# Will this change to a Trainium2 kernel pass its check?

The kernel runs 3 model parts in a row (mamba780, stable3, mt5d) on the 8 cores of one Trainium2 chip. It is written with Tile and Bass and kept as a source tree under src/, which a build step joins into one file. The check builds it, runs it in the instruction-level simulator with the race detector on, and compares the outputs with a reference. The source before the change passes.

## The change

~~~diff
--- a/src/common/arena.py
+++ b/src/common/arena.py
@@ -4,7 +4,7 @@
 KB = 1024
 BANK = 2 * KB
 LIMIT = 212_800
-SIZES = {"keys": 60 * KB, "vals": 60 * KB + 128, "proj": 37 * KB + 512, "inbox": 32_960, "fixed": 18 * KB}
+SIZES = {"keys": 60 * KB, "vals": 60 * KB + 128, "proj": 37 * KB + 512, "inbox": 25 * KB, "fixed": 20 * KB}
 REGIONS = {name: sum(list(SIZES.values())[:i]) for i, name in enumerate(SIZES)}
 assert sum(SIZES.values()) <= LIMIT
 FRAMES = {
@@ -24,6 +24,7 @@
     "stable.tail": ("keys", 48_640),
     "mt5.weights": ("keys", 0),
     "outbox": ("keys", 51_200),
+    "mt5.memory": ("keys", 53_760),
     "mt5.work": ("vals", 0),
 }
 class Frame:
--- a/src/common/banks.py
+++ b/src/common/banks.py
@@ -5,8 +5,8 @@
     "link": (1,), "val": (0,), "mix": (2,), "part": (0, 1, 5, 7), "squares": (3,), "y0": (2,),
     "turn": (6, 7, 3, 4), "s_hT": (0, 5, 1), "project": (2,), "windows": (3, 4, 7, 6), "scores": (5, 0, 1),
     "by_sequence": (3,), "spread": (0, 7, 5), "values": (4, 2), "y1_a": (1,), "y1_r": (7,), "y1_rows": (7,),
-    "gains": (5,), "memT": (5, 6), "mem_keys": (5, 6), "mem_values": (5, 6), "mem_turn": (1,), "stats": (0,),
-    "a_qkv": (1, 2, 3), "a_score": (1, 2), "a_turn": (0,), "mixed": (4, 7), "mixed_turn": (3,), "back": (3, 4),
+    "gains": (5,), "memT": (5, 6), "mem_keys": (5, 6), "mem_values": (5, 6), "mem_turn": (1,), "stats": (0,), "a_col": (7,), "c_col": (0,),
+    "a_qkv": (1, 2, 3), "a_score": (1, 2), "a_turn": (0,), "mixed": (4,), "back": (3, 4),
     "c_q": (5,), "c_score": (1, 6), "c_turn": (5, 0), "gate_up": (1, 2), "down": (2,),
 }
 
--- a/src/common/softmax.py
+++ b/src/common/softmax.py
@@ -6,12 +6,15 @@
         self.top, self.low, self.total, self.inv = (frame.tile(f"{name}_{t}", [rows, groups], F4) for t in ("top", "low", "total", "inv"))
         self.prob = frame.tile(name + "_prob", [rows, groups, n], BF)
     def peak(self, g, score):
+        self.k.nc.vector.tensor_reduce(self.top[:, g : g + 1], score, AX.X, OP.max)
+    def lower(self, g):
         one = slice(g, g + 1)
-        self.k.nc.vector.tensor_reduce(self.top[:, one], score, AX.X, OP.max)
         self.k.nc.vector.tensor_scalar(self.low[:, one], self.top[:, one], self.minus, None, OP.mult)
     def exp(self, g, score):
         one = slice(g, g + 1)
         self.k.nc.scalar.activation(self.prob[:, g, :], score, FN.Exp, bias=self.low[:, one], scale=self.scale, accum_out=self.total[:, one])
-    def invert(self):
-        self.k.nc.vector.reciprocal(self.inv[:], self.total[:])
+    def norm(self, g):
+        one = slice(g, g + 1)
+        self.k.nc.vector.reciprocal(self.inv[:, one], self.total[:, one])
+        self.k.nc.vector.tensor_scalar(self.prob[:, g, :], self.prob[:, g, :], self.inv[:, one], None, OP.mult)
 
--- a/src/main.py
+++ b/src/main.py
@@ -4,7 +4,7 @@
 ALL = ("core_a", "core_b", "hbm")
 BY_COLUMN = ("mamba780_w_z", "mamba780_w_dt", "stable3_w_q", "stable3_w_k", "stable3_w_v", "mt5d_w_gate", "mt5d_w_up")
 BY_ENTRY = ("mamba780_dt_bias", "mamba780_a_log", "mamba780_skip", "mamba780_g_o")
-BY_ROW = ("mamba780_w_o", "mt5d_mem")
+BY_ROW = ("mamba780_w_o",)
 BY_HEAD = ("stable3_k_past", "stable3_v_past")
 def input_shard_spec():
     spec = {name: (None, ALL) for name in BY_COLUMN}
--- a/src/mamba780/load.py
+++ b/src/mamba780/load.py
@@ -10,9 +10,8 @@
     act.dma_start(out=m.g_a[:], in_=ins["mamba780_g_a"].rearrange("(p j) -> p j", j=KT))
     act.dma_start(out=m.w_dt[:], in_=ins["mamba780_w_dt"].rearrange("(p j) n -> p j n", j=KT))
     state = ins["mamba780_w_u"].rearrange("(p j) n -> p j n", j=KT)[:, 0:FIRST_ROWS, WIDE:]
+    m.dt_bias, m.a_log = (row_to_all(k, m.work, n, ins["mamba780_" + n], BF, queue=act) for n in ("dt_bias", "a_log"))
     act.dma_start(out=m.w_state[0][:], in_=state)
-    m.mem = m.work.tile("mem", list(ins["mt5d_mem"].shape), BF)
-    act.dma_start(out=m.mem[:], in_=ins["mt5d_mem"][:, :])
 def load_weights(k, m):
     ins = k.ins
     wu = ins["mamba780_w_u"].rearrange("(p j) n -> p j n", j=KT)
@@ -25,13 +24,11 @@
         (m.w_o, pieces(m.w_o[:], ins["mamba780_w_o"].rearrange("(c p) n -> p c n", p=P), 1)),
     )
 def load_small(k, m):
-    act, pool, ins, w = k.nc.scalar, k.nc.gpsimd, k.ins, m.work
+    act, ins, w = k.nc.scalar, k.ins, m.work
     m.taps_own = w.tile("taps_own", [TAPS, OWN], BF)
     m.taps_state = w.tile("taps_state", [TAPS, NU * P - OWN], BF)
     act.dma_start(out=m.taps_state[:], in_=ins["mamba780_taps"][:, WIDE:])
     m.g_o = w.tile("g_o", [NCH, P], BF)
     act.dma_start(out=m.g_o[:], in_=ins["mamba780_g_o"].rearrange("(c p) -> c p", p=P))
-    m.a_log = row_to_all(k, w, "a_log", ins["mamba780_a_log"], BF)
-    m.dt_bias = row_to_all(k, w, "dt_bias", ins["mamba780_dt_bias"], BF)
-    m.skip = row_to_all(k, w, "skip", ins["mamba780_skip"], BF)
+    m.skip = row_to_all(k, w, "skip", ins["mamba780_skip"], BF, queue=act)
 
--- a/src/mt5d/attend.py
+++ b/src/mt5d/attend.py
@@ -3,7 +3,7 @@
 from src.common.softmax import Softmax
 from src.common.types import BF, F4, FN, OP, P
 from src.mt5d.config import B, HE, MEM, NK, NM, OWN_HEADS, SCALE
-from src.mt5d.norm import column, stats
+from src.mt5d.norm import HALVES, Stats
 HEADS = [slice(h * HE, (h + 1) * HE) for h in range(OWN_HEADS)]
 def project_back(k, d, name, every, w_o, x):
     nc, w = k.nc, d.work
@@ -25,70 +25,80 @@
 def mask(k, d):
     k.nc.gpsimd.memset(d.mask[:], 0.0)
     select(k.nc, d.mask[:], OP.is_ge, MASKED, 1, -1)
-def weigh_values(k, d, soft, pT, v, msg, name):
-    nc = k.nc
-    banks = [k.bank("mixed", [B, HE], F4, h) for h in range(OWN_HEADS)]
+def weigh_values(k, pT, v, msg):
+    ps = k.bank("mixed", [P, B], F4)
     for h, part in enumerate(HEADS):
-        chain(nc, banks[h][:], ((p, v[c][:, part]) for c, p in enumerate(pT[h])))
-    soft.invert()
-    mix = d.work.tile(name + "_mix", [B, P], BF)
-    for h, part in enumerate(HEADS):
-        nc.vector.tensor_scalar(mix[:, part], banks[h][:], soft.inv[:, h : h + 1], None, OP.mult)
-    back = k.bank("mixed_turn", [P, B], BF)
-    flip(k, back[:], mix[:])
-    nc.vector.tensor_copy(msg[:], back[:])
+        chain(k.nc, ps[part, :], ((v[c][:, part], p) for c, p in enumerate(pT[h])))
+    k.nc.vector.tensor_copy(msg[:], ps[:])
 def self_attend(k, d, x, msg, gap):
     nc, w = k.nc, d.work
     xg, sq = w.tile("a_xg", [P, NK, B], BF), w.tile("a_sq", [P, NK, B], BF)
-    nc.vector.tensor_tensor(xg[:], x, d.gain[:, 0:NK].unsqueeze(2).to_broadcast([P, NK, B]), OP.mult)
-    nc.scalar.activation(sq[:], x, FN.Square)
     qps, kps, vps = k.bank("a_qkv", [P, B], F4, 0), k.bank("a_qkv", [P, B], F4, 1), k.bank("a_qkv", [B, P], F4, 2)
-    rstd = stats(k, d, "a", sq)
+    row, col = Stats(k, d, "a", sq), Stats(k, d, "a_col", sq, column=True)
+    for half, part in enumerate(HALVES):
+        nc.scalar.activation(sq[:, part, :], x[:, part, :], FN.Square)
+        gain = d.gain[:, 0:NK][:, part].unsqueeze(2).to_broadcast([P, NK // 2, B])
+        nc.vector.tensor_tensor(xg[:, part, :], x[:, part, :], gain, OP.mult)
+        row.add(half)
+    rstd = row.rstd()
     chain(nc, qps[:], ((d.w_q[:, j, :], xg[:, j, :]) for j in range(NK)))
     chain(nc, kps[:], ((d.w_k[:, j, :], xg[:, j, :]) for j in range(NK)))
-    chain(nc, vps[:], ((xg[:, j, :], d.w_v[:, j, :]) for j in range(NK)))
-    rcol = column(k, d, "a", sq)
+    value = [(xg[:, j, :], d.w_v[:, j, :]) for j in range(NK)]
+    chain(nc, vps[:], value[HALVES[0]], last=False)
     qT, kT, v = w.tile("a_q", [P, B], BF), w.tile("a_k", [P, B], BF), w.tile("a_v", [B, P], BF)
     nc.vector.tensor_tensor(qT[:], qps[:], rstd[:], OP.mult)
     nc.vector.tensor_tensor(kT[:], kps[:], rstd[:], OP.mult)
     score = w.tile("a_score", [B, OWN_HEADS, B], F4)
     soft = Softmax(k, w, "a", B, OWN_HEADS, B, 1.0)
+    banks = [k.bank("a_score", [B, B], F4, h) for h in range(OWN_HEADS)]
     for h, part in enumerate(HEADS):
-        ps = k.bank("a_score", [B, B], F4, h)
-        nc.tensor.matmul(ps[:], lhsT=qT[part, :], rhs=kT[part, :], start=True, stop=True)
-        nc.vector.scalar_tensor_tensor(score[:, h, :], ps[:], SCALE, d.mask[:], OP.mult, OP.add)
+        nc.tensor.matmul(banks[h][:], lhsT=qT[part, :], rhs=kT[part, :], start=True, stop=True)
+    chain(nc, vps[:], value[HALVES[1]], first=False)
+    for half in range(2):
+        col.add(half)
+    rcol = col.rstd()
+    for h in range(OWN_HEADS):
+        nc.vector.scalar_tensor_tensor(score[:, h, :], banks[h][:], SCALE, d.mask[:], OP.mult, OP.add)
         soft.peak(h, score[:, h, :])
+        soft.lower(h)
         soft.exp(h, score[:, h, :])
     nc.vector.tensor_scalar(v[:], vps[:], rcol[:], None, OP.mult)
     gap()
     pps, pT = k.bank("a_turn", [B, OWN_HEADS, B], BF), w.tile("a_pT", [B, OWN_HEADS, B], BF)
     for h in range(OWN_HEADS):
+        soft.norm(h)
         flip(k, pps[:, h, :], soft.prob[:, h, :])
     nc.scalar.copy(pT[:], pps[:])
-    weigh_values(k, d, soft, [[pT[:, h, :]] for h in range(OWN_HEADS)], [v[:]], msg, "a")
+    weigh_values(k, [[pT[:, h, :]] for h in range(OWN_HEADS)], [v[:]], msg)
 def cross_attend(k, d, xb, sq, msg, between):
     nc, w = k.nc, d.work
-    qps = k.bank("c_q", [P, B], F4)
-    chain(nc, qps[:], ((d.w_cq[:, j, :], xb[:, j, :]) for j in range(NK)))
+    qps, col = k.bank("c_q", [P, B], F4), Stats(k, d, "c_col", sq, column=True)
+    for half, part in enumerate(HALVES):
+        chain(nc, qps[:], ((d.w_cq[:, j, :], xb[:, j, :]) for j in range(NK)[part]), first=half == 0, last=half == 1)
+        col.add(half)
     qT = w.tile("c_q", [P, B], BF)
     nc.vector.tensor_copy(qT[:], qps[:])
-    rcol = column(k, d, "c", sq)
+    rcol = col.rstd()
     plus, minus = w.tile("c_plus", [B, 1], F4), w.tile("c_minus", [B, 1], F4)
-    nc.vector.tensor_scalar(minus[:], rcol[:], -SCALE, None, OP.mult)
-    nc.vector.tensor_scalar(plus[:], rcol[:], SCALE, None, OP.mult)
     soft = Softmax(k, w, "c", B, OWN_HEADS, MEM, (plus, minus))
     for h, part in enumerate(HEADS):
         ps = k.bank("c_score", [B, MEM], F4, h)
         for at, n in ((0, 512), (512, MEM - 512)):
             nc.tensor.matmul(ps[:, at : at + n], lhsT=qT[part, :], rhs=d.kT[part, at : at + n], start=True, stop=True)
         soft.peak(h, ps[:])
+        if h == 0:
+            nc.vector.tensor_scalar(minus[:], rcol[:], -SCALE, None, OP.mult)
+            nc.vector.tensor_scalar(plus[:], rcol[:], SCALE, None, OP.mult)
+        soft.lower(h)
         soft.exp(h, ps[:])
-    between()
     pT = w.tile("c_pT", [P, OWN_HEADS, NM, B], BF)
     for h in range(OWN_HEADS):
+        soft.norm(h)
+        if h == 0:
+            between()
         pps = k.bank("c_turn", [P, NM, B], BF, h)
         for c in range(NM):
             flip(k, pps[:, c, :], soft.prob[:, h, c * P : (c + 1) * P])
-        nc.vector.tensor_copy(pT[:, h, :, :], pps[:])
-    weigh_values(k, d, soft, [[pT[:, h, c, :] for c in range(NM)] for h in range(OWN_HEADS)], [d.v[:, c, :] for c in range(NM)], msg, "c")
+        (nc.vector.tensor_copy if h else nc.scalar.copy)(pT[:, h, :, :], pps[:])
+    weigh_values(k, [[pT[:, h, c, :] for c in range(NM)] for h in range(OWN_HEADS)], [d.v[:, c, :] for c in range(NM)], msg)
 
--- a/src/mt5d/config.py
+++ b/src/mt5d/config.py
@@ -5,7 +5,6 @@
 HEAD_CORES = 6
 MEM = 640
 NM = MEM // 128
-OWN_MEM = MEM // 8
 HID = 2048
 OWN_HID = HID // 8
 NH = OWN_HID // 128
--- a/src/mt5d/ffn.py
+++ b/src/mt5d/ffn.py
@@ -2,21 +2,24 @@
 from src.common.pe import chain
 from src.common.types import BF, CORES, F4, FN, OP, P
 from src.mt5d.config import B, GELU_A, GELU_B, NH, NK
-from src.mt5d.norm import stats
+from src.mt5d.norm import HALVES, Stats
 def hidden(k, d, xb, sq, msg, between):
     nc, w = k.nc, d.work
     wide = [P, NH, B]
     xg = w.tile("f_xg", [P, NK, B], BF)
-    for part in (slice(0, 3), slice(3, NK)):
-        gain = d.gain[:, 2 * NK : 3 * NK][:, part].unsqueeze(2).to_broadcast([P, 3, B])
+    ps, stats = [k.bank("gate_up", wide, F4, i) for i in range(2)], Stats(k, d, "m", sq)
+    for t in ps:
+        nc.tensor.matmul(t[:].rearrange("p c b -> p (c b)"), lhsT=k.consts.ident[:], rhs=k.consts.zero[:, 0 : NH * B], start=True, stop=False)
+    for half, part in enumerate(HALVES):
+        gain = d.gain[:, 2 * NK : 3 * NK][:, part].unsqueeze(2).to_broadcast([P, NK // 2, B])
         nc.vector.tensor_tensor(xg[:, part, :], xb[:, part, :], gain, OP.mult)
-    ps = [k.bank("gate_up", wide, F4, i) for i in range(2)]
-    for i, wt in enumerate((d.w_gate, d.w_up)):
-        for c in range(NH):
-            chain(nc, ps[i][:, c, :], ((wt[:, j, c * P : (c + 1) * P], xg[:, j, :]) for j in range(NK)))
-        if i == 0:
-            rstd = stats(k, d, "m", sq)
+        stats.add(half)
+        if half == 1:
+            rstd = stats.rstd()
             between()
+        for i, wt in enumerate((d.w_gate, d.w_up)):
+            for c in range(NH):
+                chain(nc, ps[i][:, c, :], ((wt[:, j, c * P : (c + 1) * P], xg[:, j, :]) for j in range(NK)[part]), first=False, last=half == 1 and c == NH - 1)
     rows = rstd[:].unsqueeze(1).to_broadcast(wide)
     g, u, a, t = (w.tile("f_" + n, wide, F4) for n in "guat")
     nc.vector.tensor_tensor(g[:], ps[0][:], rows, OP.mult)
--- a/src/mt5d/memory.py
+++ b/src/mt5d/memory.py
@@ -1,21 +1,23 @@
 from src.common.pe import chain, flip
-from src.common.types import BF, CORES, F4, P
-from src.mt5d.config import NK, NM, OWN_MEM
-CUT = 6
-def share(k, mem, msg):
-    ps = k.bank("memT", [P, NK, OWN_MEM], BF)
+from src.common.types import BF, F4, P
+from src.mt5d.config import MEM, NK, NM
+BANKS = ((0, 512), (512, MEM - 512))
+def turn(k, d):
     for j in range(NK):
-        flip(k, ps[:, j, :], mem[:, j * P : (j + 1) * P])
-    k.nc.scalar.copy(msg[:], ps[:])
-def project(k, memT, w, out, bank):
-    for i, (a, b) in enumerate(((0, CUT), (CUT, CORES))):
-        ps = k.bank(bank, [P, b - a, OWN_MEM], F4, i)
-        chain(k.nc, ps[:], ((w[:, j, :], memT[:, a:b, j, :]) for j in range(NK)))
-        k.nc.vector.tensor_copy(out[:, a * OWN_MEM : b * OWN_MEM], ps[:].rearrange("p r n -> p (r n)"))
-def keys(k, d, memT):
-    project(k, memT, d.w_ck, d.kT, "mem_keys")
-def values(k, d, memT):
-    project(k, memT, d.w_cv, d.vT, "mem_values")
+        ps = k.bank("memT", [P, NM, P], BF, j)
+        for c in range(NM):
+            flip(k, ps[:, c, :], d.mem[:, c, j * P : (j + 1) * P])
+        (k.nc.vector.tensor_copy if j % 2 else k.nc.scalar.copy)(d.memT[:, j, :], ps[:].rearrange("p c n -> p (c n)"))
+def project(k, d, w, out, stage, banks=(0, 1)):
+    for i in banks:
+        at, n = BANKS[i]
+        ps = k.bank(stage, [P, n], F4, i)
+        chain(k.nc, ps[:], ((w[:, j, :], d.memT[:, j, at : at + n]) for j in range(NK)))
+        k.nc.vector.tensor_copy(out[:, at : at + n], ps[:])
+def keys(k, d, banks):
+    project(k, d, d.w_ck, d.kT, "mem_keys", banks)
+def values(k, d):
+    project(k, d, d.w_cv, d.vT, "mem_values")
     ps = k.bank("mem_turn", [P, NM, P], BF)
     for c in range(NM):
         flip(k, ps[:, c, :], d.vT[:, c * P : (c + 1) * P])
--- a/src/mt5d/norm.py
+++ b/src/mt5d/norm.py
@@ -1,17 +1,16 @@
 from src.common.norms import rsqrt_mean
 from src.common.pe import chain
-from src.common.types import F4, FN, P
+from src.common.types import F4, P
 from src.mt5d.config import B, D, EPS, NK
-def squares(k, sq, x):
-    for g in range(2):
-        part = slice(3 * g, 3 * g + 3)
-        k.nc.scalar.activation(sq[:, part, :], x[:, part, :], FN.Square)
-def stats(k, d, name, sq):
-    ps = k.bank("stats", [P, B], F4)
-    chain(k.nc, ps[:], ((k.consts.ones[:], sq[:, j, :]) for j in range(NK)))
-    return rsqrt_mean(k, d.work, name, ps[:], D, EPS)
-def column(k, d, name, sq):
-    ps = k.bank("stats", [B, 1], F4)
-    chain(k.nc, ps[:], ((sq[:, j, :], k.consts.ones[:, 0:1]) for j in range(NK)))
-    return rsqrt_mean(k, d.work, name + "_col", ps[:], D, EPS)
+HALVES = (slice(0, NK // 2), slice(NK // 2, NK))
+class Stats:
+    def __init__(self, k, d, name, sq, column=False):
+        self.k, self.d, self.name, self.sq, self.column = k, d, name, sq, column
+        self.ps = k.bank(name, [B, 1], F4) if column else k.bank("stats", [P, B], F4)
+    def add(self, half):
+        ones, blocks = self.k.consts.ones, range(NK)[HALVES[half]]
+        pairs = [(self.sq[:, j, :], ones[:, 0:1]) if self.column else (ones[:], self.sq[:, j, :]) for j in blocks]
+        chain(self.k.nc, self.ps[:], pairs, first=half == 0, last=half == 1)
+    def rstd(self):
+        return rsqrt_mean(self.k, self.d.work, self.name, self.ps[:], D, EPS)
 
--- a/src/mt5d/plan.py
+++ b/src/mt5d/plan.py
@@ -10,9 +10,11 @@
     d.w_o, d.w_co = (f.tile("d_w_" + n, [P, NK, D], BF) for n in ("o", "co"))
     d.w_gate, d.w_up = (f.tile("d_w_" + n, [P, NK, OWN_HID], BF) for n in ("gate", "up"))
     d.w_down = f.tile("d_w_down", [P, HID // P, P], BF)
-    d.tiles = {n: getattr(d, n) for n in ("w_ck", "w_cv", "w_q", "w_k", "w_v", "w_cq", "w_o", "w_co", "w_gate", "w_up", "w_down")}
+    d.mem = f.tile("d_mem", [P, NM, D], BF)
+    d.tiles = {n: getattr(d, n) for n in ("mem", "w_ck", "w_cv", "w_q", "w_k", "w_v", "w_cq", "w_o", "w_co", "w_gate", "w_up", "w_down")}
     d.kT, d.vT = (f.tile(n, [P, MEM], BF) for n in ("d_kT", "d_vT"))
     d.v = f.tile("d_v", [P, NM, P], BF)
+    d.memT = k.arena.frame("mt5.memory").tile("d_memT", [P, NK, MEM], BF)
     return d
 def plan_work(k, d):
     d.work = k.arena.frame("mt5.work")
--- a/src/schedule.py
+++ b/src/schedule.py
@@ -28,10 +28,9 @@
     "cross": ((P, dc.B), BF, False),
     "hidden": ((P, dc.NH * dc.B), BF, False),
     "y2": ((dc.B, P), BF, False),
-    "memT": ((P, dc.NK, dc.OWN_MEM), BF, False),
 }
 def run(k, stack):
-    k.x = x = Exchange(k, stack, MESSAGES, ("mix", "y0", "memT"))
+    k.x = x = Exchange(k, stack, MESSAGES, ("mix", "y0"))
     stack.enter_context(k.tc.manual_schedule(engines={ENG.PE, ENG.DVE, ENG.Activation, ENG.SP}))
     m, s = m_plan(k), s_plan.plan(k)
     switch(k, LOGS)
@@ -46,7 +45,6 @@
     s_norm.weights(k, s)
     soft.masks(k, s)
     mamba(k, m, x)
-    memory.share(k, m.mem, x.mine["memT"])
     s_plan.plan_cache(k, s)
     s_load.load_keys(k, s, 0, 8)
     s_load.load_weights(k, s, (1, 2))
@@ -113,7 +111,7 @@
         values.values(k, s, i, x.mine[f"heads{i}"])
         x.gather(f"heads{i}")
     k.stream.hold(x.ready(f"heads{i}"))
-    k.stream.load(*d_load.parts(k, d, "w_q", "w_k", "w_v", "w_ck"))
+    k.stream.load(*d_load.parts(k, d, "mem", "w_q", "w_k", "w_v", "w_ck"))
     return d
 def decoder(k, s, d, x):
     d_load.load_small(k, d)
@@ -126,29 +124,31 @@
         s_out.out_a(k, s, i, got)
     k.nc.vector.tensor_copy(x.mine["y1a"][:], s.a_ps[:])
     y1 = x.gather("y1a")
-    memT = x.gather("memT")
+    memory.turn(k, d)
     every = s_out.join(k, d.work, heads, x.cc.last_trigger)
     k.stream.hold(x.mark("y1a"))
-    k.stream.load(*d_load.parts(k, d, "w_cv", "w_o", "w_cq"))
+    k.stream.load(*d_load.parts(k, d, "w_o", "w_cv", "w_cq"))
     x0 = y1[:, 0 : dc.NK, :]
-    attend.self_attend(k, d, x0, x.mine["self"], lambda: memory.keys(k, d, memT))
+    attend.self_attend(k, d, x0, x.mine["self"], lambda: memory.keys(k, d, (1,)))
     mixed = x.gather("self")
-    k.stream.hold(x.mark("self"))
+    k.stream.hold(x.ready("self"))
     k.stream.load(*d_load.parts(k, d, "w_co"), *s_load.parts_out(k, s, 0), *d_load.parts(k, d, "w_gate", "w_up"))
-    memory.values(k, d, memT)
+    memory.keys(k, d, (0,))
+    memory.values(k, d)
     d_load.fold(k, d, 1, (d.w_cq,))
     x1, x1b, sq, keep = attend.project_back(k, d, "a", mixed, d.w_o, x0)
     attend.cross_attend(k, d, x1b, sq, x.mine["cross"], keep)
     mixed = x.gather("cross")
-    s_out.out_r(k, s, every, 0)
-    k.stream.hold(x.mark("cross"))
-    k.stream.load(*d_load.parts(k, d, "w_down"), *s_load.parts_out(k, s, 1))
+    warm(k, 8)
+    k.stream.hold(x.ready("cross"))
+    k.stream.load(*s_load.parts_out(k, s, 1), *d_load.parts(k, d, "w_down"))
     x2, x2b, sq, keep = attend.project_back(k, d, "c", mixed, d.w_co, x1)
     ffn.hidden(k, d, x2b, sq, x.mine["hidden"], lambda: switch(k, TANH))
     hid = x.gather("hidden")
     keep()
     ffn.residual(k, d, x2)
-    s_out.out_r(k, s, every, 1)
+    for half in range(2):
+        s_out.out_r(k, s, every, half)
     k.nc.scalar.copy(x.mine["y1r"][:], s.r_ps[:])
     seen = x.mark("hidden")
     s_norm.store(k, s, seen)
~~~

## Review

The diff shrinks the inbox region, grows fixed, and adds the frame mt5.memory at offset 53760 of keys. How does src/common/arena.py place frames, and which frames share bytes with the new one?

~~~text
$ cat -n src/common/arena.py | sed -n '1,75p'
1	from math import prod
2	from src.common.banks import PLAN
3	from src.common.types import SIZE
4	KB = 1024
5	BANK = 2 * KB
6	LIMIT = 212_800
7	SIZES = {"keys": 60 * KB, "vals": 60 * KB + 128, "proj": 37 * KB + 512, "inbox": 32_960, "fixed": 18 * KB}
8	REGIONS = {name: sum(list(SIZES.values())[:i]) for i, name in enumerate(SIZES)}
9	assert sum(SIZES.values()) <= LIMIT
10	FRAMES = {
11	    "fixed": ("fixed", 0),
12	    "inbox": ("inbox", 0),
13	    "mamba.front": ("keys", 0),
14	    "mamba.back": ("vals", 0),
15	    "stable.weights": ("proj", 0),
16	    "stable.keys": ("keys", 0),
17	    "stable.early": ("vals", 53_760),
18	    "stable.spent": ("inbox", 0),
19	    "stable.scores": ("proj", 0),
20	    "stable.vals": ("vals", 0),
21	    "stable.w_oR": ("proj", 25_600),
22	    "stable.w_oA": ("proj", 12_800),
23	    "stable.probs": ("proj", 6_144),
24	    "stable.tail": ("keys", 48_640),
25	    "mt5.weights": ("keys", 0),
26	    "outbox": ("keys", 51_200),
27	    "mt5.work": ("vals", 0),
28	}
29	class Frame:
30	    def __init__(self, arena, name, skip):
31	        self.arena, self.name = arena, name
32	        region, first = FRAMES[name]
33	        self.base, self.size = REGIONS[region], SIZES[region]
34	        self.top = first + skip
35	    def tile(self, name, shape, dtype):
36	        at = self.top
37	        self.top += -(-prod(shape[1:]) * SIZE[dtype] // 32) * 32
38	        assert self.top <= self.size, f"frame {self.name}: {name} ends at {self.top} of {self.size}"
39	        return self.arena.sbuf.tile(shape, dtype, name=name, offset=self.base + at)
40	class Arena:
41	    def __init__(self, tc, stack):
42	        self.sbuf = stack.enter_context(tc.sbuf_pool(name="arena", bufs=1))
43	        self.psum = stack.enter_context(tc.psum_pool(name="banks", bufs=1))
44	    def frame(self, name, skip=0):
45	        return Frame(self, name, skip)
46	    def bank(self, stage, shape, dtype, n=0):
47	        number = PLAN[stage][n % len(PLAN[stage])]
48	        return self.psum.tile(shape, dtype, name=f"ps_{stage}", offset=number * BANK)
~~~

The placement is a bump from a fixed first offset, line 38 checking the region end but no other frame; outbox at 51200 and stable.tail at 48640 lie in keys near mt5.memory at 53760. From the plan.py hunk: how many bytes do the mt5.weights tiles take, and with what skip?

~~~text
$ cat -n src/mt5d/plan.py | sed -n '1,40p'
1	from src.common.types import BF, F4, P
2	from src.mt5d.config import B, D, HEAD_CORES, HID, MEM, NK, NM, OWN_HID
3	class Decoder:
4	    pass
5	def plan(k):
6	    d = Decoder()
7	    d.mine = k.pid % HEAD_CORES
8	    f = k.arena.frame("mt5.weights")
9	    d.w_ck, d.w_cv, d.w_q, d.w_k, d.w_v, d.w_cq = (f.tile("d_w_" + n, [P, NK, P], BF) for n in ("ck", "cv", "q", "k", "v", "cq"))
10	    d.w_o, d.w_co = (f.tile("d_w_" + n, [P, NK, D], BF) for n in ("o", "co"))
11	    d.w_gate, d.w_up = (f.tile("d_w_" + n, [P, NK, OWN_HID], BF) for n in ("gate", "up"))
12	    d.w_down = f.tile("d_w_down", [P, HID // P, P], BF)
13	    d.tiles = {n: getattr(d, n) for n in ("w_ck", "w_cv", "w_q", "w_k", "w_v", "w_cq", "w_o", "w_co", "w_gate", "w_up", "w_down")}
14	    d.kT, d.vT = (f.tile(n, [P, MEM], BF) for n in ("d_kT", "d_vT"))
15	    d.v = f.tile("d_v", [P, NM, P], BF)
16	    return d
17	def plan_work(k, d):
18	    d.work = k.arena.frame("mt5.work")
19	    d.mask = d.work.tile("a_mask", [B, B], F4)
~~~

The arena lines gave the first offsets in keys of outbox, stable.tail and mt5.memory, not their ends. From the src/schedule.py hunk: which phases order the messages?

~~~text
$ cat -n src/schedule.py | sed -n '1,80p'
1	from src.common.consts import Consts
2	from src.common.exchange import Exchange
3	from src.common.pe import warm
4	from src.common.tables import LOGS, TANH, switch
5	from src.common.types import BF, CORES, ENG, F4, P
6	from src.mamba780 import config as mc
7	from src.mamba780 import conv, decay, mix, norm, out, project, small
8	from src.mamba780 import load as m_load
9	from src.mamba780.plan import plan as m_plan
10	from src.mt5d import attend, ffn, memory
11	from src.mt5d import config as dc
12	from src.mt5d import load as d_load
13	from src.mt5d import plan as d_plan
14	from src.stable3 import config as sc
15	from src.stable3 import keys, scores, soft, values
16	from src.stable3 import load as s_load
17	from src.stable3 import norm as s_norm
18	from src.stable3 import out as s_out
19	from src.stable3 import plan as s_plan
20	from src.stable3 import project as s_project
21	MESSAGES = {
22	    "mix": ((mc.T, CORES, mc.MIX), F4, True),
23	    "y0": ((mc.T, mc.MSG), F4, False),
24	    **{f"heads{i}": ((sc.E, sc.OWN_HEADS, sc.TWO * (b - a)), BF, False) for i, (a, b) in enumerate(sc.PARTS)},
25	    "y1a": ((P, sc.B), BF, False),
26	    "y1r": ((sc.B, sc.COLS_R), BF, False),
27	    "self": ((P, dc.B), BF, False),
28	    "cross": ((P, dc.B), BF, False),
29	    "hidden": ((P, dc.NH * dc.B), BF, False),
30	    "y2": ((dc.B, P), BF, False),
31	    "memT": ((P, dc.NK, dc.OWN_MEM), BF, False),
32	}
33	def run(k, stack):
34	    k.x = x = Exchange(k, stack, MESSAGES, ("mix", "y0", "memT"))
35	    stack.enter_context(k.tc.manual_schedule(engines={ENG.PE, ENG.DVE, ENG.Activation, ENG.SP}))
36	    m, s = m_plan(k), s_plan.plan(k)
37	    switch(k, LOGS)
38	    scores.prepare(k, s)
39	    m_load.load_first(k, m)
40	    m_load.load_small(k, m)
41	    m_load.load_weights(k, m)
42	    s_load.load_weights(k, s, (0,))
43	    k.consts = Consts(k)
44	    decay.triangles(k, m)
45	    s_load.load_small(k, s)
46	    s_norm.weights(k, s)
47	    soft.masks(k, s)
48	    mamba(k, m, x)
49	    memory.share(k, m.mem, x.mine["memT"])
50	    s_plan.plan_cache(k, s)
51	    s_load.load_keys(k, s, 0, 8)
52	    s_load.load_weights(k, s, (1, 2))
53	    keys.turn(k, s, range(2))
54	    out.out(k, m, x.got["mix"], x.mine["y0"])
55	    y0 = x.gather("y0")
56	    s_plan.plan_vals(k, s, 7)
57	    s_load.load_vals(k, s, 0)
58	    keys.turn(k, s, range(2, 8))
59	    warm(k, 6)
60	    d = stable(k, s, x, y0)
61	    decoder(k, s, d, x)
62	    x.finish()
63	def mamba(k, m, x):
64	    warm(k, 8)
65	    norm.norm(k, m)
66	    project.project_dt(k, m)
67	    small.columns(k, m)
68	    decay.steps_begin(k, m)
69	    k.nc.vector.memset(m.uT[:, :, 0 : mc.TAPS - 1], 0.0)
70	    small.diagonals(k, m, (0, 1, 2))
71	    project.project_u(k, m, (0, 1, 2), k.nc.vector.tensor_copy)
72	    small.diagonals(k, m, (3, 4))
73	    decay.steps_end(k, m)
74	    project.project_u(k, m, (3, 4), k.nc.scalar.copy)
75	    conv.conv(k, m, (0, 1, 2))
76	    conv.conv(k, m, (3, 4))
77	    decay.fade(k, m)
78	    small.diagonal_skip(k, m)
79	    mix.values(k, m)
80	    mix.link(k, m)
~~~

The tiles of mt5.weights now run 37888 (through w_down), 45568 (mem), 48128 (kT, vT) and 49408 (v), past the 48640 where stable.tail begins; before, v ended at 41728. schedule.py's first 80 lines give no tail. Where are stable.tail, outbox, inbox, fixed and every other frame opened, and with what skip?

~~~text
$ grep -rnE '\.frame\(|Frame\(|tail|plan_tail|\.bank\(' src
src/stable3/soft.py:5:    nc, w = k.nc, s.tail
src/stable3/soft.py:25:    nc, w = k.nc, s.tail
src/stable3/soft.py:35:        ps = k.bank("spread", [P, VLO, g1 - g0], F4, i)
src/stable3/norm.py:30:    banks = [k.bank("s_hT", [P, 4, T], BF, g) for g in range(3)]
src/stable3/values.py:5:    s.v_new = s.tail.tile("v_new", [B, OWN_HEADS, P], BF)
src/stable3/values.py:22:    ps = k.bank("values", [P, g1 - g0, TWO, OWN_HEADS], F4, part)
src/stable3/project.py:10:        s.proj_ps = k.bank("project", [B, OWN], F4)
src/stable3/plan.py:9:    proj, early = k.arena.frame("stable.weights"), k.arena.frame("stable.early")
src/stable3/plan.py:11:    s.spent = k.arena.frame("stable.spent")
src/stable3/plan.py:21:    s.val_frame = k.arena.frame("stable.vals")
src/stable3/plan.py:23:    s.keys = [k.arena.frame("stable.keys", skip=SLOT * (n - 1 - i)).tile(f"keys{i}", [P, KEY_CHUNK * SLO * E], BF) for i in range(n)]
src/stable3/plan.py:30:    s.tail = k.arena.frame("stable.tail")
src/stable3/plan.py:31:    s.s_sb = k.arena.frame("stable.scores").tile("s_sb", [P, PAIRS, UNITS * OWN_HEADS], F4)
src/stable3/plan.py:32:    f = k.arena.frame("stable.probs")
src/stable3/plan.py:34:    f = k.arena.frame("stable.w_oR")
src/stable3/plan.py:36:    s.w_oA = k.arena.frame("stable.w_oA").tile("s_w_oA", [E, HEADS, COLS_A], BF)
src/stable3/scores.py:22:    banks = [k.bank("windows", [P, 2, OWN_HEADS, PAIRS], F4, n) for n in range(rounds)]
src/stable3/scores.py:41:    s.score_ps = [k.bank("scores", [P, PER, UNITS * OWN_HEADS], F4, g) for g in range(BANKS)]
src/stable3/scores.py:70:    ps = k.bank("by_sequence", [B, OWN_HEADS, BANK // SIZE[F4]], F4)
src/stable3/out.py:7:    s.a_ps = k.bank("y1_a", [COLS_A, B], F4)
src/stable3/out.py:22:        s.r_ps = k.bank("y1_r", [B, COLS_R], F4)
src/stable3/out.py:30:        ps = k.bank("y1_rows", [B, 4, P], BF)
src/stable3/keys.py:13:    banks = [k.bank("turn", [P, BLOCKS, P], BF, n) for n in range(BANKS)]
src/mamba780/mix.py:6:    ps = k.bank("link", [P, T], F4)
src/mamba780/mix.py:11:    vt = k.bank("val", [T, NCH, P], BF)
src/mamba780/mix.py:18:    pm = k.bank("mix", [P, NCH, T], F4)
src/mamba780/mix.py:29:    banks = [k.bank("part", [T, 2, COLS], F4, g) for g in range(4)]
src/mamba780/mix.py:36:    ss = k.bank("squares", [T, 1], F4)
src/mamba780/norm.py:19:        ps = k.bank("hT", [P, 4, T], BF, g)
src/mamba780/decay.py:40:        ps = k.bank("fade", [P, 3, T], F4, g)
src/mamba780/project.py:5:    m.dt_ps = k.bank("dt", [T, OWN_HEADS], F4)
src/mamba780/project.py:8:    ps = k.bank("u_val" if 0 in blocks else "u_state", [P, len(blocks), T], F4)
src/mamba780/project.py:18:        m.z = k.bank("z", [P, NCH, T], F4)
src/mamba780/small.py:6:    ps = k.bank("cols", [P, NU * TAPS + NCH + 1], BF)
src/mamba780/plan.py:7:    f, b = k.arena.frame("mamba.front"), k.arena.frame("mamba.back")
src/mamba780/conv.py:8:    ps = k.bank("conv_val" if 0 in blocks else "conv_state", [P, len(blocks), T], F4)
src/mamba780/out.py:11:    py = k.bank("y0", [T, COLS], F4)
src/schedule.py:95:    x.open(k.arena.frame("outbox"))
src/common/kern.py:9:        self.fixed = self.arena.frame("fixed")
src/common/kern.py:11:        return self.arena.bank(stage, shape, dtype, n)
(63 lines in all)
~~~

The frame search and the arena lines concern placement; the order of the phases after line 80 is still unseen. In src/schedule.py, when are the stable tiles planned and last used, and when do the memory load, memory.turn and memory.values run in the decoder?

~~~text
$ cat -n src/schedule.py | sed -n '81,160p'
81	    project.project_z(k, m, (0, 1, 2))
82	    conv.gate(k, m)
83	    switch(k, LOGS)
84	    mix.mix(k, m, x.mine["mix"])
85	    x.trade("mix")
86	def stable(k, s, x, y0):
87	    vec, act = k.nc.vector.tensor_copy, k.nc.scalar.copy
88	    s_norm.norm(k, s, y0)
89	    s_project.project(k, s, 0)
90	    s_norm.rows(k, s, y0)
91	    scores.begin(k, s)
92	    s_project.queries(k, s)
93	    scores.queries(k, s)
94	    s_plan.plan_late(k, s)
95	    x.open(k.arena.frame("outbox"))
96	    new_key = [lambda i=i: s_project.project(k, s, 1, slice(i, i + 1)) for i in range(len(s_norm.ORDER))]
97	    new_key[0]()
98	    scores.scores(k, s, new_key[1:], lambda: s_project.keep(k, s, 1, vec), [*s.w[1], s.hT, s.proj_ps, s.kv])
99	    s_project.new_scores(k, s)
100	    s_plan.plan_vals(k, s, 1)
101	    values.clear(k, s)
102	    s_load.load_vals(k, s, 7)
103	    k.stream.load(*s_load.parts_out(k, s, "a"))
104	    d = d_plan.plan(k)
105	    scores.by_sequence(k, s)
106	    s_project.project(k, s, 2)
107	    s_out.begin_a(k, s)
108	    soft.weigh(k, s)
109	    soft.spread(k, s)
110	    s_project.keep(k, s, 2, act)
111	    values.new_values(k, s)
112	    for i in range(len(sc.PARTS)):
113	        values.values(k, s, i, x.mine[f"heads{i}"])
114	        x.gather(f"heads{i}")
115	    k.stream.hold(x.ready(f"heads{i}"))
116	    k.stream.load(*d_load.parts(k, d, "w_q", "w_k", "w_v", "w_ck"))
117	    return d
118	def decoder(k, s, d, x):
119	    d_load.load_small(k, d)
120	    heads = [x.got[f"heads{i}"] for i in range(len(sc.PARTS))]
121	    d_plan.plan_work(k, d)
122	    attend.mask(k, d)
123	    d_load.gain_columns(k, d)
124	    warm(k, 14)
125	    for i, got in enumerate(heads):
126	        s_out.out_a(k, s, i, got)
127	    k.nc.vector.tensor_copy(x.mine["y1a"][:], s.a_ps[:])
128	    y1 = x.gather("y1a")
129	    memT = x.gather("memT")
130	    every = s_out.join(k, d.work, heads, x.cc.last_trigger)
131	    k.stream.hold(x.mark("y1a"))
132	    k.stream.load(*d_load.parts(k, d, "w_cv", "w_o", "w_cq"))
133	    x0 = y1[:, 0 : dc.NK, :]
134	    attend.self_attend(k, d, x0, x.mine["self"], lambda: memory.keys(k, d, memT))
135	    mixed = x.gather("self")
136	    k.stream.hold(x.mark("self"))
137	    k.stream.load(*d_load.parts(k, d, "w_co"), *s_load.parts_out(k, s, 0), *d_load.parts(k, d, "w_gate", "w_up"))
138	    memory.values(k, d, memT)
139	    d_load.fold(k, d, 1, (d.w_cq,))
140	    x1, x1b, sq, keep = attend.project_back(k, d, "a", mixed, d.w_o, x0)
141	    attend.cross_attend(k, d, x1b, sq, x.mine["cross"], keep)
142	    mixed = x.gather("cross")
143	    s_out.out_r(k, s, every, 0)
144	    k.stream.hold(x.mark("cross"))
145	    k.stream.load(*d_load.parts(k, d, "w_down"), *s_load.parts_out(k, s, 1))
146	    x2, x2b, sq, keep = attend.project_back(k, d, "c", mixed, d.w_co, x1)
147	    ffn.hidden(k, d, x2b, sq, x.mine["hidden"], lambda: switch(k, TANH))
148	    hid = x.gather("hidden")
149	    keep()
150	    ffn.residual(k, d, x2)
151	    s_out.out_r(k, s, every, 1)
152	    k.nc.scalar.copy(x.mine["y1r"][:], s.r_ps[:])
153	    seen = x.mark("hidden")
154	    s_norm.store(k, s, seen)
155	    y1r = x.gather("y1r", behind=seen)
156	    ffn.down(k, d, hid, x.mine["y2"])
157	    y2 = x.gather("y2")
158	    s_out.rows_a(k, d.work, y1)
159	    s_out.rows_r(k, y1r)
160	    ffn.store(k, y2)
~~~

schedule.py line 104 plans the decoder tiles before soft.weigh and soft.spread at 108-109, and soft.py lines 5 and 25 take tiles from s.tail. Which tiles of stable.tail lie from 48640 of keys, over the last 768 bytes of d_v, and who writes and reads them?

~~~text
$ cat -n src/stable3/soft.py | sed -n '1,50p'
1	from src.common.consts import select
2	from src.common.types import AX, BF, F4, FN, OP, P
3	from src.stable3.config import B, G, G_PIECES, OWN_HEADS, SCALE, SHI, SLO, TWO, VHI, VLO
4	def weigh(k, s):
5	    nc, w = k.nc, s.tail
6	    col = [B, OWN_HEADS]
7	    top, low, gap, total, fresh, inv = (w.tile("s_" + n, col, F4) for n in ("top", "low", "gap", "sum", "fresh", "inv"))
8	    prob = w.tile("s_prob", [B, VLO, OWN_HEADS, VHI], BF)
9	    for two in (slice(0, 2), slice(2, 4)):
10	        nc.vector.tensor_reduce(top[:, two], s.t[:, two, :], AX.X, OP.max)
11	        nc.vector.tensor_tensor(top[:, two], top[:, two], s.s_new[:, two], OP.max)
12	        nc.vector.tensor_scalar(low[:, two], top[:, two], -SCALE, None, OP.mult)
13	    nc.vector.tensor_tensor(gap[:], s.s_new[:], top[:], OP.subtract)
14	    for h in range(OWN_HEADS):
15	        one = slice(h, h + 1)
16	        src = s.t[:, h, :].rearrange("b (l v two) -> b l v two", l=SLO, two=2)
17	        dst = prob[:, :, h, :].rearrange("b (two l) v -> b l v two", two=2)
18	        nc.scalar.activation(dst, src, FN.Exp, bias=low[:, one], scale=SCALE, accum_out=total[:, one])
19	        if h == 1:
20	            nc.scalar.activation(fresh[:], gap[:], FN.Exp, scale=SCALE)
21	    nc.vector.tensor_tensor(total[:], total[:], fresh[:], OP.add)
22	    nc.vector.reciprocal(inv[:], total[:])
23	    s.prob, s.exp_new, s.inv = prob, fresh, inv
24	def spread(k, s):
25	    nc, w = k.nc, s.tail
26	    prob, fresh, inv = s.prob, s.exp_new, s.inv
27	    for h in range(OWN_HEADS):
28	        one = prob[:, :, h, :]
29	        nc.vector.tensor_scalar(one, one, inv[:, h : h + 1], None, OP.mult)
30	    s.fresh = w.tile("s_fresh_normed", [B, OWN_HEADS], F4)
31	    nc.vector.tensor_tensor(s.fresh[:], fresh[:], inv[:], OP.mult)
32	    pick = k.consts.ident[0:B, 0:B].rearrange("b (g a) -> b a g", a=TWO)
33	    banks = []
34	    for i, (g0, g1) in enumerate(G_PIECES):
35	        ps = k.bank("spread", [P, VLO, g1 - g0], F4, i)
36	        for a in range(TWO):
37	            rows = slice(a * P // TWO, (a + 1) * P // TWO)
38	            for sl in range(VLO):
39	                nc.tensor.matmul(ps[rows, sl, :], lhsT=prob[:, sl, :, :].rearrange("b h x -> b (h x)"), rhs=pick[:, a, g0:g1], start=True, stop=True)
40	        banks.append(ps)
41	    for i, ps in enumerate(banks):
42	        if i == len(banks) - 1:
43	            for n in range(TWO * OWN_HEADS):
44	                nc.scalar.activation(s.p[i][:, n, :, :], ps[:], FN.Copy, scale=s.p_mask[:, n : n + 1])
45	        else:
46	            full = [P, TWO * OWN_HEADS, *ps.shape[1:]]
47	            mask = s.p_mask[:].unsqueeze(2).unsqueeze(3).to_broadcast(full)
48	            nc.vector.tensor_tensor(s.p[i][:], ps[:].unsqueeze(1).to_broadcast(full), mask, OP.mult)
49	def masks(k, s):
50	    s.p_mask = k.fixed.tile("p_mask", [P, TWO * OWN_HEADS], F4)
~~~

Two tiles may cover the same bytes of keys while d_v is planned at schedule.py line 104. Which files of the library decide what an allocation with an explicit offset does to an older tile it overlaps, and what a later access to that older tile then meets?

~~~text
$ grep -rnE 'overlap|released|stale|use.after|offset=' docs
(library or docs, not printed)
~~~

schedule.py line 95 opens the outbox and line 34 makes the Exchange with early names. The diff drops memT from MESSAGES and from the early names and shrinks the inbox to 25600 bytes. How large are the outbox and inbox tiles, what does the outbox skip, and what do ready and mark return?

~~~text
$ cat -n src/common/exchange.py | sed -n '1,80p'
1	from concourse import mybir
2	from src.common.types import CORES
3	BEHIND = mybir.DependencyInfo(mybir.DependencyClass.NoSync, mybir.DependencyReason.DATA)
4	GROUP = [list(range(CORES))]
5	class Exchange:
6	    def __init__(self, k, stack, shapes, early):
7	        inbox = k.arena.frame("inbox")
8	        self.k, self.shapes, self.mine = k, shapes, {}
9	        self.open(k.fixed, early)
10	        self.got = {n: inbox.tile("in_" + n, list(s) if trade else [s[0], CORES, *s[1:]], d) for n, (s, d, trade) in shapes.items()}
11	        self.cc = stack.enter_context(k.tc.collective(replica_groups=GROUP, shared_outs=[t[:] for t in self.got.values()], sems=len(shapes) + 1))
12	        *sems, self.local = self.cc.sems
13	        self.sem = dict(zip(shapes, sems))
14	        self.sent = 0
15	    def open(self, frame, names=None):
16	        for n, (shape, dtype, _) in self.shapes.items():
17	            if n in (names or set(self.shapes) - set(self.mine)):
18	                self.mine[n] = frame.tile("out_" + n, list(shape), dtype)
19	    def _send(self, name, behind=None, **pattern):
20	        mine, got = self.mine[name], self.got[name]
21	        n = self.cc.remote_dma_broadcast_einops(got[:], mine[:], remote_sem=self.sem[name], local_sem=self.local, **pattern)
22	        if behind is not None:
23	            self.k.tc.add_manual_dep(self.cc.last_trigger.ins, behind.ins.name, BEHIND, reason="no transfer beside a more urgent one")
24	        self.sent += self.k.nc.gpsimd.remote_dma_broadcast_local_sem_inc
25	        self.cc.wait_inc(self.sem[name], n, acquire=[got[:]])
26	        return got
27	    def gather(self, name, behind=None):
28	        free = " ".join("abcd"[: len(self.mine[name].shape) - 1])
29	        return self._send(name, behind, repeat=f"R p {free} -> S p R {free}")
30	    def trade(self, name):
31	        free = " ".join("abcd"[: len(self.mine[name].shape) - 2])
32	        return self._send(name, rearrange=f"R p S {free} -> S p R {free}")
33	    def mark(self, name):
34	        return self._touch("seen_" + name, self.got[name])
35	    def ready(self, name):
36	        return self._touch("sent_" + name, self.mine[name])
37	    def _touch(self, name, tile):
38	        dims = "abcd"[: len(tile.shape) - 1]
39	        one = tile[(slice(None),) + (slice(0, 1),) * len(dims)].rearrange(f"p {' '.join(dims)} -> p ({' '.join(dims)})")
40	        spot = self.k.fixed.tile(name, [tile.shape[0], 1], tile.dtype)
41	        return self.k.nc.gpsimd.tensor_copy(spot[:], one)
42	    def finish(self):
43	        self.cc.wait_inc(self.local, self.sent, acquire_for_writing=[t[:] for t in self.mine.values()], block_collective=True)
~~~

values.py line 5 puts v_new over d_v; the small columns and s_prob of soft.py lines 7 and 8 follow it. The search pointed to docs/trainium-docs/programming-models/02-tile.md lines 36 and 48. Outbox sizes still need the config. What waits does Tile add between hand-placed tiles, and what becomes of a tile whose bytes were taken?

~~~text
$ cat -n docs/trainium-docs/programming-models/02-tile.md | sed -n '24,80p'
(library or docs, not printed)
~~~

schedule.py lines 24-30 give the outbox messages in terms of constants, and the outbox starts at 51200, 2560 bytes under mt5.memory. Do the values of B, E, PARTS, COLS_R, OWN_HEADS, VLO, VHI, SLO and KEY_CHUNK place a message on the bytes of d_memT?

~~~text
$ grep -rnE '^(from|import|B|D|E|G|G_PIECES|T|MIX|MSG|OWN|OWN_HID|PARTS|PARTS.*|COLS|COLS_[AR]|HEADS|OWN_HEADS|TWO|NH|NK|VLO|VHI|SLO|SHI|SLOT|KEY_CHUNK|[A-Z_, ]+) *(=|import)|^P,|P = ' src/stable3/config.py
1:B = 96
2:FIRST = 32
3:D = 2560
4:HEADS, OWN_HEADS, E = 32, 4, 80
5:OWN = OWN_HEADS * E
6:SCALE = 0.111803399
7:EPS = 1e-6
8:TURN = 10
9:NA, NB = 8, 4
10:START_B, START_C = 1024, 1536
11:SHI, SLO = 32, 4
12:PAIRS = B // 2
13:BLOCKS = 5
14:UNITS = 2 * SLO
15:PAD = 128
16:VHI, VLO, TWO = 16, 8, 2
17:G = B // TWO
18:COLS_A, COLS_R, START_R = 128, 192, 1024
19:BEYOND = 64
20:G_PIECES = ((0, 8), (8, 24), (24, 48))
21:KEY_CHUNK, VAL_CHUNK = 12, 6
22:PARTS = ((0, 40), (40, 48))
~~~

Exchange line 7 and plan.py line 11 both open frames at offset 0 of inbox, and remote cores write the inbox. Stable keys also lie under d_mem and d_memT. What does src/stable3/plan.py place in inbox, keys, vals and proj, in which order?

~~~text
$ cat -n src/stable3/plan.py | sed -n '1,45p'
1	from src.common.types import BF, F4, P
2	from src.mamba780.config import T
3	from src.stable3.config import B, COLS_A, COLS_R, D, E, G, HEADS, KEY_CHUNK, NA, NB, G_PIECES, OWN, OWN_HEADS, PAD, PAIRS, SLO, START_C, TWO, UNITS, VAL_CHUNK, VLO
4	SLOT = KEY_CHUNK * SLO * E * 2
5	class Stable:
6	    pass
7	def plan(k):
8	    s = Stable()
9	    proj, early = k.arena.frame("stable.weights"), k.arena.frame("stable.early")
10	    s.work = early
11	    s.spent = k.arena.frame("stable.spent")
12	    s.turns = k.fixed
13	    s.w = [[proj.tile(f"w_{c}{b}", [P, n, OWN], BF) for b, n in (("A", NA), ("B", NB), ("C", NA))] for c in "qkv"]
14	    s.x = k.fixed.tile("s_x", [T, START_C + COLS_R], BF)
15	    s.xn = early.tile("s_xn", [T, D - 1024], BF)
16	    s.hT = k.fixed.tile("s_hT", [P, NA + NB + NA, B], BF)
17	    s.kv = k.fixed.tile("s_kv", [B, 2, OWN_HEADS, E], F4)
18	    s.q_pad = early.tile("q_pad", [B, OWN_HEADS, PAD + E + PAD], BF)
19	    return s
20	def plan_cache(k, s):
21	    s.val_frame = k.arena.frame("stable.vals")
22	    n = B // KEY_CHUNK
23	    s.keys = [k.arena.frame("stable.keys", skip=SLOT * (n - 1 - i)).tile(f"keys{i}", [P, KEY_CHUNK * SLO * E], BF) for i in range(n)]
24	    s.vals = []
25	def plan_vals(k, s, n):
26	    for i in range(len(s.vals), len(s.vals) + n):
27	        pad = 64 if i == G // VAL_CHUNK - 1 else 0
28	        s.vals.append(s.val_frame.tile(f"vals{i}", [P, VAL_CHUNK * VLO * E + pad], BF))
29	def plan_late(k, s):
30	    s.tail = k.arena.frame("stable.tail")
31	    s.s_sb = k.arena.frame("stable.scores").tile("s_sb", [P, PAIRS, UNITS * OWN_HEADS], F4)
32	    f = k.arena.frame("stable.probs")
33	    s.p = [f.tile(f"p_diag{i}", [P, TWO * OWN_HEADS, VLO, g1 - g0], BF) for i, (g0, g1) in enumerate(G_PIECES)]
34	    f = k.arena.frame("stable.w_oR")
35	    s.w_oR = [f.tile(f"s_w_oR{i}", [E, HEADS // 2, COLS_R], BF) for i in range(2)]
36	    s.w_oA = k.arena.frame("stable.w_oA").tile("s_w_oA", [E, HEADS, COLS_A], BF)
~~~

02-tile.md line 48 orders a first write behind earlier tiles' last use; config lines give outbox terms, plan.py line 11 keeps stable.spent. In src, do chain, row_to_all, consts.zero, the parts of mem and remaining users of squares, stats, OWN_MEM and spent fit the diff?

~~~text
$ grep -rnE 'def (chain|row_to_all|parts|warm|flip|fold|hold|load|pieces)\b|\.zero\b|zero *=|"mem"|mt5d_|OWN_MEM|squares\(|import .*(squares|stats|column)|stats\(|column\(k|spent\.tile|matmul\(.*(first|start=.*(n|i|j) )|^B, |^B =|self\.zero|w = .*spent' src
src/main.py:5:BY_COLUMN = ("mamba780_w_z", "mamba780_w_dt", "stable3_w_q", "stable3_w_k", "stable3_w_v", "mt5d_w_gate", "mt5d_w_up")
src/main.py:7:BY_ROW = ("mamba780_w_o", "mt5d_mem")
src/main.py:14:def tile_stack_mamba780_stable3_mt5d_kernel(tc, ins, outs):
src/stable3/config.py:1:B = 96
src/stable3/project.py:29:    nc, w = k.nc, s.spent
src/stable3/scores.py:19:    s.q = [s.spent.tile(f"q_win{c}", [P, len(mine), OWN_HEADS, PAIRS], BF) for c, mine in enumerate(by_block())]
src/stable3/scores.py:43:        k.nc.tensor.matmul(ps[:].rearrange("p a c -> p (a c)"), lhsT=k.consts.ident[:], rhs=k.consts.zero, start=True, stop=False)
src/mamba780/load.py:14:    m.mem = m.work.tile("mem", list(ins["mt5d_mem"].shape), BF)
src/mamba780/load.py:15:    act.dma_start(out=m.mem[:], in_=ins["mt5d_mem"][:, :])
src/schedule.py:31:    "memT": ((P, dc.NK, dc.OWN_MEM), BF, False),
src/common/stream.py:4:def pieces(dst, src, n):
src/common/stream.py:12:    def hold(self, ins):
src/common/stream.py:14:    def load(self, *loads):
src/common/consts.py:16:        zero = fixed.tile("zero", [P, 1], BF)
src/common/consts.py:18:        self.zero = zero[:].to_broadcast([P, 512])
src/common/bcast.py:1:def row_to_all(k, frame, name, dram, dtype, rows=128, queue=None):
src/common/pe.py:2:def chain(nc, out, pairs, first=True, last=True):
src/common/pe.py:5:        ins = nc.tensor.matmul(out, lhsT=lhsT, rhs=rhs, start=first and i == 0, stop=last and i == len(pairs) - 1)
src/common/pe.py:7:def warm(k, n):
src/common/pe.py:10:        k.nc.tensor.matmul(ps[:], lhsT=k.consts.ident[:], rhs=k.consts.zero, start=True, stop=True)
src/common/pe.py:11:def flip(k, out, in_):
src/mt5d/norm.py:5:def squares(k, sq, x):
src/mt5d/norm.py:9:def stats(k, d, name, sq):
src/mt5d/norm.py:13:def column(k, d, name, sq):
src/mt5d/config.py:1:B = 96
src/mt5d/config.py:8:OWN_MEM = MEM // 8
src/mt5d/memory.py:3:from src.mt5d.config import NK, NM, OWN_MEM
src/mt5d/memory.py:6:    ps = k.bank("memT", [P, NK, OWN_MEM], BF)
src/mt5d/memory.py:12:        ps = k.bank(bank, [P, b - a, OWN_MEM], F4, i)
src/mt5d/memory.py:14:        k.nc.vector.tensor_copy(out[:, a * OWN_MEM : b * OWN_MEM], ps[:].rearrange("p r n -> p (r n)"))
src/mt5d/ffn.py:5:from src.mt5d.norm import stats
src/mt5d/ffn.py:18:            rstd = stats(k, d, "m", sq)
src/mt5d/attend.py:6:from src.mt5d.norm import column, stats
src/mt5d/attend.py:46:    rstd = stats(k, d, "a", sq)
src/mt5d/attend.py:50:    rcol = column(k, d, "a", sq)
src/mt5d/attend.py:75:    rcol = column(k, d, "c", sq)
src/mt5d/load.py:9:        k.nc.gpsimd.dma_start(out=d.gains[i * NK : (i + 1) * NK, :], in_=k.ins["mt5d_" + name].rearrange("(j p) -> j p", p=P))
src/mt5d/load.py:10:def parts(k, d, *names):
src/mt5d/load.py:15:        src = k.ins["mt5d_" + name].rearrange("(j p) n -> p j n", p=P)[:, :, cols]
src/mt5d/load.py:23:def fold(k, d, which, tiles):
(41 lines in all)
~~~

The last lines show chain with first and last, row_to_all with queue, a 512-wide zero and no caller of squares; they do not show how parts picks columns for mem or the end of the spent tiles.

## Verdict

1. The change loads the whole memory on each core, drops the memT message, adds d_mem and d_memT, splits chains, and moves PSUM banks and loads.
2. Outbox: with B = 96 the messages take 640+128+192+384+192+192+384+256 = 2368 bytes; 51200+2368 = 53568, under d_memT at 53760. d_memT takes 6*640*2 = 7680 and ends at 61440, the end of keys.
3. d_v now ends at 49408, over stable.tail at 48640. memory.values writes d_v after the heads phase; 02-tile.md line 48 makes that first write wait for the tail tiles' last use. d_mem and d_memT on old keys are ordered likewise.
4. Inbox: memT was last, 8*960 = 7680 bytes; the old assert bounds the rest by 32960-7680 = 25280, under 25600, and other offsets stay. The end of the spent tiles was not read: open, likely small.
5. Banks: both out_r calls now follow the hidden phase, so bank 7 is likely free for a_col. Bank 0 serves stats, then a_turn, then c_col, then c_turn, then stats again, each likely read before the next write.
6. gate_up is opened by a zero matmul, as scores.py line 43 does; chain in pe.py lines 2-5 takes first and last. The c = 0 rows get no stop of their own: open, likely harmless.
7. load.py line 15 rearranges mem as (j p) n; its column choice was not read: open, and the risk that weighs most. It likely takes all columns, so the kernel likely passes.

Forecast: passes.

## The check

~~~text
tile_stack_mamba780_stable3_mt5d.py: 42 modules, 1414 lines
Relative error of output 0 in the simulator: 4.151e-03
Relative error of output 1 in the simulator: 5.145e-03
Relative error of output 2 in the simulator: 7.862e-03
1 passed
~~~

## What the pass rests on

The check passed, so the hazards left open, the column choice for mem, the end of the spent tiles and the unstopped gate_up rows, did not fire. The outbox ends at 53568 and d_memT begins at 53760. What happens when d_memT begins at out_self, 51200+640+128+192+384 = 52544?

The first offset of mt5.memory keeps d_memT clear of the outbox messages. At 52544 d_memT covers out_self. memory.turn writes d_memT first, so the copy on the vector engine into out_self must wait for the last read of d_memT, in memory.values. Some of those matmuls reuse bank 5 behind the vector copy that empties mem_keys in keys(0), and that copy stands behind the out_self copy in the manual order. Each then waits on the other, so Tile's scheduler should report a deadlock at the build.

~~~diff
--- a/src/common/arena.py
+++ b/src/common/arena.py
@@ -24,7 +24,7 @@
     "stable.tail": ("keys", 48_640),
     "mt5.weights": ("keys", 0),
     "outbox": ("keys", 51_200),
-    "mt5.memory": ("keys", 53_760),
+    "mt5.memory": ("keys", 52_544),
     "mt5.work": ("vals", 0),
 }
 class Frame:
~~~

Likely a deadlock at the build from Tile's scheduler: the vector copy into out_self should wait for the slot of d_memT to be released, whose last readers in memory.values wait for vector copies behind it.

~~~text
tile_stack_mamba780_stable3_mt5d.py: 42 modules, 1414 lines
E   concourse.bass_interp.DeadlockException: Deadlock detected!
E   Tile out_self_1398 (needed by I-2542, InstTensorCopy from src/mt5d/attend.py:32) is waiting for a slot of tag 'offset=52544 bytes=192 bufs=1 align_bytes=32' of pool 'arena' (bufs=1); live tiles on the bytes of that tag's free slots: d_memT_1728.
E   Tile ps_mem_values_2569 (needed by I-2570, InstMatmult from src/common/pe.py:5) is waiting for a slot of tag 'offset=10240 bytes=2048 bufs=1 align_bytes=32' of pool 'banks' (bufs=1); all of that tag's slots are held by ps_mem_keys_2561.
E   If the tiles on a line above must be live at the same time, raise bufs= for their tag or give some of them another tag.
E   If tiles on the same bytes must be live at the same time, give one of them other bytes, for example with offset= or a larger ring window.
Core 0 deadlocked waiting for tile slot out_self_1398 (space=SB, bytes=24576, tag=Some("offset=52544 bytes=192 bufs=1 align_bytes=32_arena_95")) in I-2542
Core 0 deadlocked waiting for tile slot ps_mem_values_2569 (space=PSUM, bytes=262144, tag=Some("offset=10240 bytes=2048 bufs=1 align_bytes=32_banks_98")) in I-2570
(cores stuck: [0]; every core's waits and its program are in check.log)
1 failed
~~~

## Why

In src/common/arena.py mt5.memory starts at 53760 of keys and the outbox messages end at 53568, so d_memT and out_self share no bytes. With the frame at 52544 the build stopped in Tile's scheduler: the vector copy into out_self (src/mt5d/attend.py:32) waited for d_memT, whose later readers include the mem_values matmuls. One of these waited for bank 5, held by ps_mem_keys, whose emptying vector copy comes after the out_self copy. That run bears out this placement alone; the bank choices, the smaller inbox and the overlap of d_v with stable.tail are not isolated. The build failed where d_memT, still to be read by later matmuls, lay on the bytes of a message written before them; the source before the change and the version that passed lack that overlap.

Read before the verdict: src/common/arena.py:1-75, src/mt5d/plan.py:1-40, src/schedule.py:1-80, src/schedule.py:81-160, src/stable3/soft.py:1-50, src/common/exchange.py:1-80, docs/trainium-docs/programming-models/02-tile.md:24-80, src/stable3/plan.py:1-45.
